# Will this change to a Trainium2 kernel pass its check?

The kernel runs 3 model parts in a row (falcon3, mt5d, qwen306) on the 8 cores of one Trainium2 chip. It is written with Tile and Bass and kept as a source tree under src/, which a build step joins into one file. The check builds it, runs it in the instruction-level simulator with the race detector on, and compares the outputs with a reference. The source before the change passes.

## The change

~~~diff
--- a/src/mt5d/ffn.py
+++ b/src/mt5d/ffn.py
@@ -5,7 +5,7 @@
 from src.mt5d.config import DIM, HALVES
 def gain(k, n):
     return k.c.col("mt5d_g_m").unsqueeze(3).to_broadcast([128, 3, 2, n])
-def first(k):
+def first(k, behind):
     p, c = k.m, k.c
     b, u, o = k.bank[1], k.bank[2], k.bank[7]
     split = "p (r m) n -> p r m n"
@@ -19,23 +19,17 @@
     h = k.V.up(k.dve.tensor_tensor(p.l_h[:].rearrange(split, m=2), p.l_x[:].rearrange(split, m=2), gain(k, 16), ALU.mult))
     k.P.wait(sq)
     for i in range(6):
-        mm = k.pe.matmul(k.bank[0][0:16, 0:1], p.l_sq[:, i, :], c.ones[:, 0:1], start=i == 0, stop=i == 5)
-    col = p.small[0:16, 16:17]
-    _, ready = norms.power(k, col, k.bank[0][0:16, 0:1], DIM, k.P.up(mm))
+        mm = k.pe.matmul(k.bank[0][:, 0:16], c.ones[:], p.l_sq[:, i, :], start=i == 0, stop=i == 5)
+    ready = norms.rsqrt(k, p.l_r[:], k.bank[0][:, 0:16], DIM, k.P.up(mm))
+    behind()
     k.P.wait(h, *p.w_in["gate"], *p.w_in["up"])
     for n, w in enumerate(t[:, :, 128 * m:128 * m + 128] for t in (p.gate, p.up) for m in range(2)):
         for j in range(6):
             mm = k.pe.matmul(u[:, 16 * n:16 * n + 16], w[:, j, :], p.l_h[:, j, :], start=n == 0 and j == 0, stop=j == 5, skip_group_check=True)
-    k.A.wait(k.P.up(mm))
-    taken = k.A.up(k.act.copy(p.l_u[:], u[:, 0:64]))
-    k.V.wait(ready)
-    diag = k.V.up(k.dve.tensor_scalar(p.diag[0:16, 0, 0:16], c.ident_f[0:16, 0:16], col, None, ALU.mult))
-    k.P.wait(diag)
-    mm = k.P.up(k.pe.matmul(k.bank[3][:, 0:16], c.ones_f[0:16, :], p.diag[0:16, 0, 0:16], start=True, stop=True))
-    k.V.wait(mm, taken)
+    k.V.wait(k.P.up(mm), ready)
     four = "p (i n) -> p i n"
-    r = k.bank[3][:, 0:16].unsqueeze(1).to_broadcast([128, 4, 16])
-    k.A.wait(k.V.up(k.dve.tensor_tensor(p.l_g[:].rearrange(four, i=4), p.l_u[:].rearrange(four, i=4), r, ALU.mult)))
+    r = p.l_r[:].unsqueeze(1).to_broadcast([128, 4, 16])
+    k.A.wait(k.V.up(k.dve.tensor_tensor(p.l_g[:].rearrange(four, i=4), u[:, 0:64].rearrange(four, i=4), r, ALU.mult)))
     k.V.wait(k.A.up(k.act.activation(p.l_act[:], p.l_g[:, 0:32], ACT.Gelu_apprx_tanh)))
     hid = k.V.up(k.dve.tensor_tensor(p.l_hid[:].rearrange("p m n -> p (m n)"), p.l_act[:], p.l_g[:, 32:64], ALU.mult))
     k.P.wait(hid, *p.w_in["down"])
--- a/src/mt5d/load.py
+++ b/src/mt5d/load.py
@@ -17,11 +17,11 @@
     dst = getattr(k.m, "w" + name)
     src = k.ins["mt5d_w_" + name][:, ds(k.head * 128, 128)].rearrange("(p kt) n -> p kt n", kt=6)
     k.m.w_in["w" + name] = [k.w.load(dst, dst[:], src)]
-def attentions(k):
-    for n in ("q", "k", "v", "cq"):
-        head_columns(k, n)
+def source(k):
     memory(k)
     memory_columns(k, "ck")
     memory_columns(k, "cv")
-    plain(k, "wo", "w_o")
+def heads(k):
+    for n in ("q", "k", "v", "cq"):
+        head_columns(k, n)
 
--- a/src/mt5d/plan.py
+++ b/src/mt5d/plan.py
@@ -1,11 +1,11 @@
 from src.common.arena import BF16, F32
-from src.common.stages import F_DOWN, F_DOWN2, F_FFN, F_FFN2, F_FRONT, M_CO, M_CROSS, M_FFN, M_MID, M_OUT, M_QKV, M_SELF, Q_ATT, Q_FFN, Q_OUT, Q_QKV
+from src.common.stages import F_DOWN, F_DOWN2, F_FFN, F_FFN2, F_FRONT, F_WO2, M_CO, M_CROSS, M_FFN, M_MID, M_OUT, M_QKV, M_SELF, Q_ATT, Q_FFN, Q_OUT, Q_QKV
 class Plan:
     def __init__(self, a):
         self.w_in = {}
-        A = a.region("A", 24, 15)
-        self.mem = A.take("m_mem", [128, 5, 768], BF16, (F_FFN, M_CROSS))
-        self.memT = A.take("m_memT", [128, 6, 640], BF16, (F_DOWN, M_CROSS))
+        C = a.region("C", 16)
+        self.mem = C.take("m_mem", [128, 5, 768], BF16, (F_FRONT, F_WO2))
+        self.memT = C.take("m_memT", [128, 6, 640], BF16, (F_FRONT, F_WO2))
         A = a.region("A", 0, 24)
         self.wo = A.take("m_wo", [128, 6, 768], BF16, (F_FFN, M_CROSS))
         self.wco = A.take("m_wco", [128, 6, 768], BF16, (M_QKV, M_FFN))
@@ -31,7 +31,7 @@
         self.hid = B.take("m_hid", [128, 2, 192], BF16, (M_FFN, Q_FFN))
         self.l_x = B.take("m_l_x", [128, 6, 16], F32, (M_FFN, M_FFN))
         self.l_sq, self.l_h = (B.take("m_l_" + n, [128, 6, 16], BF16, (M_FFN, M_FFN)) for n in ("sq", "h"))
-        self.l_u, self.l_g = (B.take("m_l_" + n, [128, 64], F32, (M_FFN, M_FFN)) for n in "ug")
+        self.l_r, self.l_g = (B.take("m_l_" + n, [128, w], F32, (M_FFN, M_FFN)) for n, w in (("r", 16), ("g", 64)))
         self.l_act = B.take("m_l_act", [128, 32], F32, (M_FFN, M_FFN))
         self.l_hid = B.take("m_l_hid", [128, 2, 16], BF16, (M_FFN, M_FFN))
         self.g = [B.take(f"m_g{i}", [128, 2, 192], F32, (M_FFN, Q_FFN)) for i in range(2)]
--- a/src/qwen306/plan.py
+++ b/src/qwen306/plan.py
@@ -1,12 +1,12 @@
 from src.common.arena import BF16, F32
-from src.common.stages import F_FFN2, M_CO, M_FFN, M_OUT, Q_ATT, Q_FFN, Q_OUT, Q_QKV
+from src.common.stages import F_FFN2, M_CO, M_FFN, M_OUT, M_SELF, Q_ATT, Q_FFN, Q_OUT, Q_QKV
 class Plan:
     def __init__(self, a):
         self.w_in = {}
         B = a.region("B1")
         self.v_past = B.take("q_v_past", [128, 16, 4, 128], BF16, (F_FFN2 + 1, Q_ATT))
         self.k_rows = B.take("q_k_rows", [128, 16, 4, 128], BF16, (F_FFN2 + 1, Q_QKV))
-        self.kT = a.region("A", 24).take("q_kT", [128, 16, 512], BF16, (M_CO, Q_ATT))
+        self.kT = a.region("A", 24).take("q_kT", [128, 16, 512], BF16, (M_SELF, Q_ATT))
         C = a.region("C")
         self.gate, self.up = (C.take("q_" + n, [128, 8, 384], BF16, (M_FFN, Q_FFN)) for n in ("gate", "up"))
         self.sum1 = a.region("X").take("q_sum1", [128, 8, 128], BF16, (M_CO, Q_OUT))
--- a/src/schedule.py
+++ b/src/schedule.py
@@ -27,7 +27,7 @@
         k.sp_rank = k.sp.partition_id()
         k.head = k.sp_rank % m_config.ACTIVE
         load.wo(k)
-        load.gate_up(k, 0, "gate")
+        m_load.source(k)
         k.c.make_rest(k)
         front.run(k)
     attention.send(k, 0)
@@ -37,18 +37,21 @@
     with Section(k):
         k.c.turn_cols(k, k.bank[6])
         front.own_x(k)
-        warm(k, 4, 11)
+        memory.turn(k, range(5), (0, 4, 7, 2, 5))
     for t in range(2):
         with Section(k):
             if t == 0:
                 k.w.hold_sent(p.mix[1])
+                load.gate_up(k, 0, "gate")
                 load.gate_up(k, 0, "up", 0, 1)
             wo.run(k, t)
         wo.send(k, t)
     with Section(k):
         wo.squares(k)
         wo.residual(k)
-        warm(k, 4, 14)
+        memory.keys(k, (4, 7))
+        memory.values(k, 3, 0, 4, k.A, k.act.copy)
+        memory.values(k, 6, 4, 5, k.V, k.dve.tensor_copy)
     wo.send_squares(k)
     wo.send_residual(k)
     with Section(k):
@@ -64,7 +67,9 @@
         ffn.finish(k, lambda: tables(k, SILU))
         down.first(k)
         down.product(k, (4, 5))
-        m_load.attentions(k)
+        m_load.heads(k)
+        load.down(k, 1, 4)
+        m_load.plain(k, "wo", "w_o")
     down.send(k)
 def mt5d(k):
     p = k.m
@@ -72,20 +77,19 @@
         qkv.gained(k, ("wq", "wk", "wv"), "mt5d_g_a")
         qkv.gained(k, ("wcq",), "mt5d_g_c")
         down.others(k, 6)
+        down.product(k, (6,))
     with Section(k):
         tables(k, LN_EXP)
         p.norm.square(p.y0[:], reduce.add_up(k, 0, 4))
-        memory.turn(k, (0, 1), (7, 0))
+        down.product(k, (8,), by_dve=True)
     qkv.send(k)
     with Section(k):
         k.w.hold(p.norm.factors(k.bank[5]))
-        load.down(k, 1, 4)
-        memory.turn(k, (2, 3, 4), (1, 2, 3))
+        q_load.keys(k, 0, 8)
+        down.product(k, (9,))
     qkv.send_factors(k)
     with Section(k):
-        memory.keys(k, (4, 7))
-        memory.values(k, 6, 0, 4, k.A, k.act.copy)
-        memory.values(k, 2, 4, 5, k.V, k.dve.tensor_copy)
+        down.product(k, (7, 10))
     with Section(k):
         m_attention.run(k)
         k.w.hold(p.mix_in)
@@ -93,10 +97,11 @@
         m_load.paired(k, "gate", "w_gate")
         m_load.paired(k, "up", "w_up")
         m_load.plain(k, "down", "w_down")
-        q_load.keys(k, 0, 8)
+        load.down(k, 2, 4)
     m_attention.send(k, 0)
     with Section(k):
-        down.product(k, (6, 7, 8, 9))
+        k.turner.run(k, 10, (0, 1, 2, 3))
+        down.product(k, (11,))
         reduce.copy(k)
         q_attention.zeros(k)
         q_qkv.gains(k)
@@ -105,15 +110,14 @@
         k.w.hold(p.mix_in)
         q_load.front(k, "q")
         q_load.front(k, "kv")
-        load.down(k, 2, 4)
+        q_load.values(k, 0, 2)
     m_attention.send(k, 1)
     with Section(k):
-        tables(k, GELU)
-        down.product(k, (10, 11))
         k.turner.run(k, 6, (4, 5, 6))
+        down.product(k, (12, 13))
     with Section(k):
-        k.w.hold(m_ffn.first(k))
-        q_load.values(k, 0, 8)
+        k.w.hold(m_ffn.first(k, lambda: tables(k, GELU)))
+        q_load.values(k, 2, 8)
     m_ffn.send_next(k)
     with Section(k):
         m_ffn.stream(k, (4, 5, 6), 0, 3)
@@ -125,7 +129,6 @@
     with Section(k):
         tables(k, LN_EXP)
         q_load.rest(k)
-        k.turner.run(k, 10, (0, 1, 2))
     with Section(k):
         q_qkv.take_x(k, 4)
         warm(k, 7, 4)
@@ -140,7 +143,7 @@
     with Section(k):
         k.w.hold_sent(p.part[0])
         q_load.plain(k, "down", "w_down")
-        down.product(k, (12, 13, 14, 15))
+        down.product(k, (14, 15))
     down.send_rest(k, 160, 368)
     with Section(k):
         m_reduce.run(k, (4, 5))
~~~

## Review

The diff reorders src/schedule.py heavily: memory.turn, down.product, load.down and q_load calls move between sections. In which sections of that file do the moved calls stand, up to line 80?

~~~text
$ cat -n src/schedule.py | sed -n '1,80p'
1	from src.common.consts import Consts
2	from src.common.exchange import Exchange
3	from src.common.kernel import Kernel
4	from src.common.lines import Section
5	from src.common.norms import Columns
6	from src.common.warm import warm
7	from src.falcon3 import attention, down, ffn, front, load, plan, reduce, wo
8	from src.mt5d import attention as m_attention, config as m_config, cross, ffn as m_ffn, load as m_load, memory, plan as m_plan, qkv, reduce as m_reduce
9	from src.qwen306 import attention as q_attention, cache, config as q_config, ffn as q_ffn, load as q_load, plan as q_plan, qkv as q_qkv
10	LN_EXP, SILU, GELU = "natural_log_exp_and_others", "silu_and_others", "gelu_apprx_tanh_and_others"
11	def tables(k, name):
12	    k.act.preload_act_table_set(name)
13	def falcon3(k):
14	    p = k.f
15	    with Section(k):
16	        tables(k, LN_EXP)
17	        k.w.depth = 6
18	        load.x(k)
19	        k.c.make(k)
20	        load.gain(k)
21	        load.turn_rows(k)
22	        k.c.load(k)
23	        k.rank = k.pool.partition_id()
24	        load.own_x(k)
25	        k.c.load_core(k)
26	        load.qkv(k)
27	        k.sp_rank = k.sp.partition_id()
28	        k.head = k.sp_rank % m_config.ACTIVE
29	        load.wo(k)
30	        load.gate_up(k, 0, "gate")
31	        k.c.make_rest(k)
32	        front.run(k)
33	    attention.send(k, 0)
34	    with Section(k):
35	        attention.second(k)
36	    attention.send(k, 1)
37	    with Section(k):
38	        k.c.turn_cols(k, k.bank[6])
39	        front.own_x(k)
40	        warm(k, 4, 11)
41	    for t in range(2):
42	        with Section(k):
43	            if t == 0:
44	                k.w.hold_sent(p.mix[1])
45	                load.gate_up(k, 0, "up", 0, 1)
46	            wo.run(k, t)
47	        wo.send(k, t)
48	    with Section(k):
49	        wo.squares(k)
50	        wo.residual(k)
51	        warm(k, 4, 14)
52	    wo.send_squares(k)
53	    wo.send_residual(k)
54	    with Section(k):
55	        k.w.hold_sent(p.x1g[1])
56	        k.w.depth = 4
57	        load.gate_up(k, 0, "up", 1, 2)
58	        load.gate_up(k, 1)
59	        ffn.start(k)
60	        for group in (2, 3):
61	            load.gate_up(k, group)
62	        load.down(k, 0, 4)
63	        k.w.depth = 6
64	        ffn.finish(k, lambda: tables(k, SILU))
65	        down.first(k)
66	        down.product(k, (4, 5))
67	        m_load.attentions(k)
68	    down.send(k)
69	def mt5d(k):
70	    p = k.m
71	    with Section(k):
72	        qkv.gained(k, ("wq", "wk", "wv"), "mt5d_g_a")
73	        qkv.gained(k, ("wcq",), "mt5d_g_c")
74	        down.others(k, 6)
75	    with Section(k):
76	        tables(k, LN_EXP)
77	        p.norm.square(p.y0[:], reduce.add_up(k, 0, 4))
78	        memory.turn(k, (0, 1), (7, 0))
79	    qkv.send(k)
80	    with Section(k):
~~~

Lines 15 to 79 show where the old falcon3 sections and memory.turn stood; the remaining moved calls lie past line 80. In the same src/schedule.py, which sections around the mt5d and qwen306 hunks of the diff hold down.product, q_load.keys, q_load.values and turner.run?

~~~text
$ cat -n src/schedule.py | sed -n '80,159p'
80	    with Section(k):
81	        k.w.hold(p.norm.factors(k.bank[5]))
82	        load.down(k, 1, 4)
83	        memory.turn(k, (2, 3, 4), (1, 2, 3))
84	    qkv.send_factors(k)
85	    with Section(k):
86	        memory.keys(k, (4, 7))
87	        memory.values(k, 6, 0, 4, k.A, k.act.copy)
88	        memory.values(k, 2, 4, 5, k.V, k.dve.tensor_copy)
89	    with Section(k):
90	        m_attention.run(k)
91	        k.w.hold(p.mix_in)
92	        m_load.plain(k, "wco", "w_co")
93	        m_load.paired(k, "gate", "w_gate")
94	        m_load.paired(k, "up", "w_up")
95	        m_load.plain(k, "down", "w_down")
96	        q_load.keys(k, 0, 8)
97	    m_attention.send(k, 0)
98	    with Section(k):
99	        down.product(k, (6, 7, 8, 9))
100	        reduce.copy(k)
101	        q_attention.zeros(k)
102	        q_qkv.gains(k)
103	    with Section(k):
104	        cross.run(k)
105	        k.w.hold(p.mix_in)
106	        q_load.front(k, "q")
107	        q_load.front(k, "kv")
108	        load.down(k, 2, 4)
109	    m_attention.send(k, 1)
110	    with Section(k):
111	        tables(k, GELU)
112	        down.product(k, (10, 11))
113	        k.turner.run(k, 6, (4, 5, 6))
114	    with Section(k):
115	        k.w.hold(m_ffn.first(k))
116	        q_load.values(k, 0, 8)
117	    m_ffn.send_next(k)
118	    with Section(k):
119	        m_ffn.stream(k, (4, 5, 6), 0, 3)
120	        m_ffn.rest(k, (4, 5, 6))
121	    m_ffn.send(k)
122	    down.send_rest(k, 0, 160)
123	def qwen306(k):
124	    p = k.q
125	    with Section(k):
126	        tables(k, LN_EXP)
127	        q_load.rest(k)
128	        k.turner.run(k, 10, (0, 1, 2))
129	    with Section(k):
130	        q_qkv.take_x(k, 4)
131	        warm(k, 7, 4)
132	        q_qkv.run(k, 4, 5, 6, 3)
133	        warm(k, 7, 5)
134	        q_attention.scores(k, 4, 5, 6)
135	        warm(k, 7, 7)
136	        q_attention.turned(k, 4, 5, 6)
137	        q_attention.mixed(k, 4)
138	        q_ffn.parts(k, p.wo, p.mix, 2, 2, p.part[0], p.mix_in, p.w_in["wo"])
139	    q_ffn.send(k, p.sum1, p.part[0])
140	    with Section(k):
141	        k.w.hold_sent(p.part[0])
142	        q_load.plain(k, "down", "w_down")
143	        down.product(k, (12, 13, 14, 15))
144	    down.send_rest(k, 160, 368)
145	    with Section(k):
146	        m_reduce.run(k, (4, 5))
147	    y1_in = m_reduce.send(k)
148	    with Section(k):
149	        p.x_in = q_ffn.total(k, p.sum1, 5, p.x, p.x0)
150	        p.norm.begin(p.x[:], "qwen306_g_m", p.x_in, p.h)
151	        warm(k, 7, 3)
152	        factor = p.norm.factors(k.bank[6])
153	        tables(k, SILU)
154	    with Section(k):
155	        hid = q_ffn.hidden(k, factor, 0)
156	    with Section(k):
157	        q_ffn.parts(k, p.down, p.hid, 3, 2, p.part[1], hid, p.w_in["down"])
158	        warm(k, 7, 8)
159	    sum2_in = k.x.to_first(p.sum2[:], lambda r: p.sum2[:, r, :], p.part[1][:])
~~~

Lines 80 to 143 show the old order: keys load at 96, products 6 to 9 at 99, 10 and 11 at 112, 12 to 15 at 143, values load at 116. The diff moves down.product earlier and splits it, and adds by_dve. In src/falcon3/down.py, which banks, weights and waits does each product number use?

~~~text
$ cat -n src/falcon3/down.py | sed -n '1,62p'
1	from src.common.tokens import pairs
2	from src.falcon3.config import DOWN, MT5
3	def move(k, i, b, full, by_dve=False):
4	    p = k.f
5	    line, copy = (k.V, k.dve.tensor_copy) if i % 2 or by_dve else (k.A, k.act.copy)
6	    line.wait(full)
7	    for at, n in ((0, 24), (24, 8)) if i >= MT5 else ((0, 24),):
8	        src = b[:, 8 * at:8 * at + 8 * n].rearrange("p (s n) -> p s n", s=8)
9	        last = copy(p.part[1][:, :, 32 * (i - MT5) + at:32 * (i - MT5) + at + n] if i >= MT5 else p.part[0][:, :, 24 * i:24 * i + 24], src)
10	    p.bank_free[i % 4] = line.up(last)
11	def matmul(k, i, j):
12	    p, n = k.f, 256 if i >= MT5 else 192
13	    part = next(g for g in range(3) if i < DOWN[g + 1])
14	    k.P.wait(p.hid_in[j], p.down_in[part][j])
15	    return k.pe.matmul(k.bank[i % 4][:, 0:n], p.down[part][:, j, pairs(i - DOWN[part])], p.hid[:, j, 0:n], start=j == 0, stop=j == 7)
16	def others(k, bank):
17	    p, b = k.f, k.bank[bank]
18	    for i in range(MT5):
19	        for j in range(8):
20	            mm = k.pe.matmul(b[:, 64 * i:64 * i + 64], p.down[0][:, j, pairs(i)], p.hid[:, j, 192:256], start=i == 0 and j == 0, stop=j == 7,
21	                             skip_group_check=True)
22	    k.A.wait(k.P.up(mm))
23	    out = p.part[1][:, :, 320:368].rearrange("p s (i n) -> p s i n", i=MT5)
24	    k.A.up(k.act.copy(out, b[:, 0:384].rearrange("p (i s n) -> p s i n", i=MT5, s=8)))
25	def first(k):
26	    p = k.f
27	    k.P.wait(*(p.bank_free[i] for i in range(4)))
28	    for j in range(8):
29	        for i in range(4):
30	            mm = matmul(k, i, j)
31	            if j == 7:
32	                move(k, i, k.bank[i], k.P.up(mm))
33	def product(k, tiles, by_dve=False):
34	    p = k.f
35	    for i in tiles:
36	        k.P.wait(p.bank_free[i % 4])
37	        for j in range(8):
38	            mm = matmul(k, i, j)
39	        move(k, i, k.bank[i % 4], k.P.up(mm), by_dve)
40	def send(k):
41	    k.x.scatter(k.f.part_in[0][:], k.f.part[0][:], "R p S f -> S p R f")
42	def send_rest(k, lo, hi):
43	    k.x.scatter(k.f.part_in[1][:, :, lo:hi], k.f.part[1][:, :, lo:hi], "R p S f -> S p R f")
~~~

Lines 3 to 39 show down.product putting tile i on bank i%4, ordered by P.wait(bank_free[i%4]), and copied by V for odd i or by_dve. Hazards so far: banks 0 to 3 shared with memory.turn and turner, down loads over live tiles, and the new stages in the plan hunks. Where does src/falcon3/plan.py place down, part and hid?

~~~text
$ cat -n src/falcon3/plan.py | sed -n '1,70p'
1	from src.common.arena import BF16, F32
2	from src.falcon3.config import DOWN
3	from src.common.stages import F_ATT, F_DOWN, F_FFN, F_FFN2, F_FRONT, F_WO, F_WO2, M_CO, M_FFN, M_MID, M_OUT, M_QKV, M_SELF, Q_FFN, Q_OUT
4	EARLY = (F_FRONT, F_FRONT)
5	class Plan:
6	    def __init__(self, a):
7	        self.ffn_in = {}
8	        A = a.region("A")
9	        self.x_rows = A.take("f_x_rows", [128, 2, 2048], BF16, EARLY)
10	        self.xT = A.take("f_xT", [128, 16, 256], BF16, EARLY)
11	        self.wq, self.wk, self.wv = (A.take(f"f_w{n}", [128, 16, 256], BF16, EARLY) for n in "qkv")
12	        self.wo = A.take("f_wo", [128, 16, 256], BF16, (F_FRONT, F_WO2))
13	        B = a.region("B0"), a.region("B1")
14	        self.gate, self.up = ([r.take(f"f_{n}{g}", [128, 4, 1024], BF16, (F_FRONT, F_FFN)) for g in range(4)] for r, n in zip(B, ("gate", "up")))
15	        C = a.region("C")
16	        self.down_in = [[], [], []]
17	        self.down = [C.take(f"f_down{i}", [128, 8, 128 * (DOWN[i + 1] - DOWN[i])], BF16, (F_FFN, M_CO)) for i in range(3)]
18	        self.x_gained = a.region("C").take("f_x_gained", [128, 2, 256], F32, (F_FRONT, F_WO2))
19	        E = a.region("E")
20	        self.mix_all = [E.take(f"f_mix_all{t}", [128, 8, 256], BF16, (F_ATT, F_WO2)) for t in range(2)]
21	        self.x1_all = [E.take(f"f_x1_all{t}", [128, 8, 256], BF16, (F_WO, F_FFN2)) for t in range(2)]
22	        self.x1_own = E.take("f_x1_own", [128, 8, 64], BF16, (F_WO2, Q_FFN))
23	        self.ssq_all = E.take("f_ssq_all", [8, 256], F32, (F_WO, F_FFN))
24	        self.part_in = [a.region(r, at).take(f"f_part_in{i}", [128, 8, n], BF16, live) for i, (r, at, n, live) in enumerate((
25	            ("E", 0, 144, (F_DOWN, M_QKV)), ("A", 40, 368, (M_CO, Q_FFN))))]
26	        self.part = [a.region("E", 8 + 2.25 * i).take(f"f_part{i}", [128, 8, n], BF16, (F_DOWN, last)) for i, (n, last) in enumerate((
27	            (144, M_SELF), (368, Q_FFN)))]
28	        self.junk = a.region("E", 8).take("f_junk", [128, 2048], BF16, EARLY)
29	        S = a.region("S", 0, 8)
30	        self.q, self.k, self.v = (S.take(f"f_{n}", [128, 2, 256], BF16, (F_FRONT, F_ATT)) for n in "qkv")
31	        self.mix = [S.take(f"f_mix{t}", [128, 256], BF16, (F_ATT, F_WO2)) for t in range(2)]
32	        self.x_ownT = S.take("f_x_ownT", [128, 2, 256], BF16, (F_FRONT, F_WO2))
33	        self.rbc = S.take("f_rbc", [128, 256], F32, (F_FRONT, F_FFN2))
34	        self.small = S.take("f_small", [128, 16], F32, (F_FRONT, F_FFN))
35	        F = a.region("S", 8, 9)
36	        self.t1, self.t2 = (F.take(f"f_t{i}", [128, 2, 256], F32, EARLY) for i in (1, 2))
37	        self.tables = F.take("f_tables", [128, 2, 256], F32, EARLY)
38	        self.cos_rows, self.sin_rows = (F.take(f"f_{n}_rows", [128, 2, 128], BF16, EARLY) for n in ("cos", "sin"))
39	        self.diag = F.take("f_diag", [128, 2, 128], F32, EARLY)
40	        self.gain, self.gain_raw = F.take("f_gain", [128, 16], F32, EARLY), F.take("f_gain_raw", [128, 16], BF16, EARLY)
41	        W = a.region("S", 8, 8)
42	        self.x1f = [W.take(f"f_x1f{t}", [128, 2, 128], F32, (F_WO, F_FFN)) for t in range(2)]
43	        self.x1g = [W.take(f"f_x1g{t}", [128, 256], BF16, (F_WO, F_FFN)) for t in range(2)]
44	        self.sq = [W.take(f"f_sq{t}", [128, 256], BF16, (F_WO, F_WO2)) for t in range(2)]
45	        self.x1b = W.take("f_x1b", [128, 8, 64], BF16, (F_WO, F_FFN))
46	        self.ssq = W.take("f_ssq", [1, 256], F32, (F_WO, F_FFN))
47	        self.diag2 = W.take("f_diag2", [128, 2, 128], F32, (F_WO, F_FFN))
48	        T = a.region("S", 17, 4)
49	        self.p = [T.take(f"f_p{t}", [128, 256], BF16, (F_ATT, F_ATT)) for t in range(2)]
50	        self.pT = [T.take(f"f_pT{t}", [128, 2, 128], BF16, (F_ATT, F_ATT)) for t in range(2)]
51	        self.plain = a.region("S", 20).take("f_plain", [128, 2, 256], BF16, EARLY)
52	        self.x_own = a.region("S", 19).take("f_x_own", [128, 2, 256], BF16, (F_FRONT, F_ATT))
53	        self.hid = a.region("S", 0).take("f_hid", [128, 8, 256], BF16, (F_FFN, M_CO))
54	        self.act = [a.region("S", 4 + 3 * t).take(f"f_act{t}", [128, 256], F32, (F_FFN, F_FFN2)) for t in range(2)]
55	        self.glu = [a.region("S", 16 + 2 * t).take(f"f_glu{t}", [128, 2, 256], F32, (F_FFN, F_FFN2)) for t in range(2)]
56	        Y = a.region("S", 8, 5)
57	        self.y0T = Y.take("f_y0T", [128, 16, 32], BF16, (F_DOWN, Q_OUT))
58	        self.y0r = Y.take("f_y0r", [32, 2048], BF16, (M_OUT, Q_OUT))
~~~

The diff changes stage ranges of m_mem, m_memT and q_kT. Those take calls depend on region bounds and stage numbers. Which regions and stages do the take and region calls in src name for the tiles?

~~~text
$ grep -rnE '\.take\(|\.region\(|^(F|M|Q)_.*=|^[A-Z_0-9, ]+= *range|DOWN *=|MT5 *=|def (take|region)|raise|SIZE' src
src/qwen306/plan.py:6:        B = a.region("B1")
src/qwen306/plan.py:7:        self.v_past = B.take("q_v_past", [128, 16, 4, 128], BF16, (F_FFN2 + 1, Q_ATT))
src/qwen306/plan.py:8:        self.k_rows = B.take("q_k_rows", [128, 16, 4, 128], BF16, (F_FFN2 + 1, Q_QKV))
src/qwen306/plan.py:9:        self.kT = a.region("A", 24).take("q_kT", [128, 16, 512], BF16, (M_CO, Q_ATT))
src/qwen306/plan.py:10:        C = a.region("C")
src/qwen306/plan.py:11:        self.gate, self.up = (C.take("q_" + n, [128, 8, 384], BF16, (M_FFN, Q_FFN)) for n in ("gate", "up"))
src/qwen306/plan.py:12:        self.sum1 = a.region("X").take("q_sum1", [128, 8, 128], BF16, (M_CO, Q_OUT))
src/qwen306/plan.py:13:        self.sum2 = a.region("B0", 29.5).take("q_sum2", [128, 8, 128], BF16, (M_CO, Q_OUT))
src/qwen306/plan.py:14:        A = a.region("A")
src/qwen306/plan.py:15:        self.wq = A.take("q_wq", [128, 8, 256], BF16, (M_CO, Q_OUT))
src/qwen306/plan.py:16:        self.wk = A.take("q_wk", [128, 8, 128], BF16, (M_CO, Q_OUT))
src/qwen306/plan.py:17:        self.wv = A.take("q_wv", [128, 8, 128], BF16, (M_CO, Q_OUT))
src/qwen306/plan.py:18:        self.wo = A.take("q_wo", [128, 2, 1024], BF16, (M_OUT, Q_OUT))
src/qwen306/plan.py:19:        self.down = A.take("q_down", [128, 3, 1024], BF16, (M_OUT, Q_OUT))
src/qwen306/plan.py:20:        E = a.region("E", 0, 8)
src/qwen306/plan.py:22:        self.qpad = E.take("q_qpad", [128, 16, 32], BF16, live)
src/qwen306/plan.py:23:        self.qrow = E.take("q_qrow", [128, 4, 32], BF16, live)
src/qwen306/plan.py:24:        self.x = E.take("q_x", [128, 8, 16], F32, live)
src/qwen306/plan.py:25:        self.x0 = E.take("q_x0", [128, 8, 16], BF16, live)
src/qwen306/plan.py:26:        self.h = E.take("q_h", [128, 8, 16], BF16, live)
src/qwen306/plan.py:27:        self.sq = E.take("q_sq", [128, 8, 16], BF16, live)
src/qwen306/plan.py:28:        self.r = E.take("q_r", [128, 16], F32, live)
src/qwen306/plan.py:29:        self.col = E.take("q_col", [16, 1], F32, live)
src/qwen306/plan.py:31:            E.take("q_" + n, [128, 48], F32, live) for n in ("u", "usq", "ur", "t", "gain", "gain_cos"))
src/qwen306/plan.py:32:        self.inv = E.take("q_inv", [128, 32], F32, live)
src/qwen306/plan.py:33:        self.k = E.take("q_k", [128, 16], BF16, live)
src/qwen306/plan.py:34:        self.v = E.take("q_v", [16, 128], BF16, live)
src/qwen306/plan.py:35:        self.s2 = E.take("q_s2", [128, 16], F32, live)
src/qwen306/plan.py:36:        self.small = E.take("q_small", [128, 8], F32, live)
src/qwen306/plan.py:37:        self.p = E.take("q_p", [128, 528], BF16, live)
src/qwen306/plan.py:38:        self.pT = E.take("q_pT", [128, 5, 32], BF16, live)
src/qwen306/plan.py:39:        self.mix = E.take("q_mix", [128, 2, 16], BF16, live)
src/qwen306/plan.py:40:        self.part = [E.take(f"q_part{i}", [128, 128], BF16, live) for i in range(2)]
src/qwen306/plan.py:41:        self.g = E.take("q_g", [128, 2, 48], F32, live)
src/qwen306/plan.py:42:        self.act = E.take("q_act", [128, 48], F32, live)
src/qwen306/plan.py:43:        self.hid = E.take("q_hid", [128, 3, 16], BF16, live)
src/qwen306/plan.py:44:        S = a.region("S", 13, 5)
src/qwen306/plan.py:45:        self.y2T = S.take("q_y2T", [128, 8, 16], BF16, (Q_FFN, Q_OUT))
src/qwen306/plan.py:46:        self.y2r = S.take("q_y2r", [16, 1024], BF16, (Q_FFN, Q_OUT))
src/qwen306/qkv.py:5:def take_x(k, A):
(152 lines in all)
~~~

The falcon3 plan puts down tiles at C from 0 and hid at S 0, both until M_CO; line 9 of src/qwen306/plan.py puts kT at A 24. The grep gave no arena rule. In src/mt5d/plan.py, where do the memory columns, the turned memory, the keys and the values lie, and from which stage?

~~~text
$ cat -n src/mt5d/plan.py | sed -n '1,62p'
1	from src.common.arena import BF16, F32
2	from src.common.stages import F_DOWN, F_DOWN2, F_FFN, F_FFN2, F_FRONT, M_CO, M_CROSS, M_FFN, M_MID, M_OUT, M_QKV, M_SELF, Q_ATT, Q_FFN, Q_OUT, Q_QKV
3	class Plan:
4	    def __init__(self, a):
5	        self.w_in = {}
6	        A = a.region("A", 24, 15)
7	        self.mem = A.take("m_mem", [128, 5, 768], BF16, (F_FFN, M_CROSS))
8	        self.memT = A.take("m_memT", [128, 6, 640], BF16, (F_DOWN, M_CROSS))
9	        A = a.region("A", 0, 24)
10	        self.wo = A.take("m_wo", [128, 6, 768], BF16, (F_FFN, M_CROSS))
11	        self.wco = A.take("m_wco", [128, 6, 768], BF16, (M_QKV, M_FFN))
12	        self.x = A.take("m_x", [128, 6, 192], F32, (M_MID, Q_FFN))
13	        self.sq = a.region("A", 45.75).take("m_sq", [128, 6, 192], BF16, (M_MID, M_FFN))
14	        self.h = a.region("E", 8).take("m_h", [128, 6, 192], BF16, (M_MID, Q_FFN))
15	        D = a.region("D")
16	        for n in ("wck", "wcv", "wq", "wk", "wv", "wcq"):
17	            setattr(self, n, D.take("m_" + n, [128, 6, 128], BF16, (F_FRONT, M_CROSS)))
18	        self.ck = D.take("m_ck", [128, 640], BF16, (F_FRONT, M_CROSS))
19	        self.cv = D.take("m_cv", [128, 5, 128], BF16, (F_FRONT, M_CROSS))
20	        B = a.region("B0")
21	        self.gate = B.take("m_gate", [128, 6, 256], BF16, (F_FFN2, Q_FFN))
22	        self.up = B.take("m_up", [128, 6, 256], BF16, (F_FFN2, Q_FFN))
23	        self.down = B.take("m_down", [128, 2, 768], BF16, (F_FFN2, Q_FFN))
24	        self.y0_all = B.take("m_y0_all", [128, 8, 144], BF16, (M_QKV, M_CROSS))
25	        self.r_all = B.take("m_r_all", [128, 8, 24], F32, (M_QKV, M_FFN))
26	        self.mix_all = [t.take(f"m_mix_all{i}", [128, 8, 192], BF16, (M_SELF, M_FFN)) for i, t in enumerate((B, D))]
27	        self.part_in = B.take("m_part_in", [128, 8, 144], BF16, (M_FFN, Q_OUT))
28	        self.next_in = B.take("m_next_in", [128, 8, 96], BF16, (M_FFN, Q_QKV))
29	        self.part = B.take("m_part", [128, 8, 6, 24], BF16, (M_SELF, Q_OUT))
30	        self.next = B.take("m_next", [128, 6, 16], BF16, (M_FFN, Q_ATT))
31	        self.hid = B.take("m_hid", [128, 2, 192], BF16, (M_FFN, Q_FFN))
32	        self.l_x = B.take("m_l_x", [128, 6, 16], F32, (M_FFN, M_FFN))
33	        self.l_sq, self.l_h = (B.take("m_l_" + n, [128, 6, 16], BF16, (M_FFN, M_FFN)) for n in ("sq", "h"))
34	        self.l_u, self.l_g = (B.take("m_l_" + n, [128, 64], F32, (M_FFN, M_FFN)) for n in "ug")
35	        self.l_act = B.take("m_l_act", [128, 32], F32, (M_FFN, M_FFN))
36	        self.l_hid = B.take("m_l_hid", [128, 2, 16], BF16, (M_FFN, M_FFN))
37	        self.g = [B.take(f"m_g{i}", [128, 2, 192], F32, (M_FFN, Q_FFN)) for i in range(2)]
38	        self.act = [B.take(f"m_act{i}", [128, 192], F32, (M_FFN, Q_FFN)) for i in range(2)]
39	        S = a.region("S", 4, 4)
40	        live = (F_DOWN2, Q_FFN)
41	        self.y0 = S.take("m_y0", [128, 6, 24], BF16, live)
42	        self.ysq = S.take("m_ysq", [128, 6, 24], BF16, live)
43	        self.r = S.take("m_r", [128, 24], F32, live)
44	        self.small = S.take("m_small", [128, 24], F32, live)
45	        self.qk = S.take("m_qk", [128, 2, 192], BF16, live)
46	        self.mix = S.take("m_mix", [128, 192], BF16, live)
47	        self.inv = S.take("m_inv", [128, 192], F32, live)
48	        self.memT_in, self.cv_in = [], []
49	        S = a.region("S", 13, 8)
50	        self.vT = S.take("m_vT", [128, 192], BF16, (M_QKV, M_SELF))
51	        self.v = S.take("m_v", [128, 2, 128], BF16, (M_QKV, M_SELF))
52	        self.p = [S.take(f"m_p{g}", [128, n], BF16, (M_SELF, M_SELF)) for g, n in enumerate((128, 128, 192))]
53	        self.pT = [S.take(f"m_pT{g}", [128, n, 128], BF16, (M_SELF, M_SELF)) for g, n in enumerate((1, 1, 2))]
54	        S = a.region("S", 13, 8)
55	        self.cp = [S.take(f"m_cp{g}", [128, 640], BF16, (M_CROSS, M_CROSS)) for g in range(3)]
56	        self.cpT = [S.take(f"m_cpT{g}", [128, 5, 128], BF16, (M_CROSS, M_CROSS)) for g in range(3)]
57	        S = a.region("S", 16, 5)
58	        self.diag = S.take("m_diag", [128, 2, 128], F32, (M_FFN, M_OUT))
59	        self.y1T = S.take("m_y1T", [128, 6, 24], BF16, (M_OUT, Q_OUT))
60	        self.y1r = S.take("m_y1r", [24, 768], BF16, (M_OUT, Q_OUT))
~~~

The plan hunks use stages F_FRONT, F_WO2, M_SELF and M_CROSS. What are the order of the F stages, the region sizes and starts, and the checks in src/common?

~~~text
$ grep -rnE 'F_FRONT|REGIONS|assert|raise|DOWN =|DOWN,|MT5 =|bank_free|hold\(|hold_sent\(|kT|k_rows|y0r|turner|\.free|def region|def take|self\.stage|ranges|"A":' src
src/schedule.py:44:                k.w.hold_sent(p.mix[1])
src/schedule.py:55:        k.w.hold_sent(p.x1g[1])
src/schedule.py:81:        k.w.hold(p.norm.factors(k.bank[5]))
src/schedule.py:91:        k.w.hold(p.mix_in)
src/schedule.py:105:        k.w.hold(p.mix_in)
src/schedule.py:113:        k.turner.run(k, 6, (4, 5, 6))
src/schedule.py:115:        k.w.hold(m_ffn.first(k))
src/schedule.py:128:        k.turner.run(k, 10, (0, 1, 2))
src/schedule.py:141:        k.w.hold_sent(p.part[0])
src/schedule.py:178:    k.turner = cache.Turner(k)
src/qwen306/plan.py:8:        self.k_rows = B.take("q_k_rows", [128, 16, 4, 128], BF16, (F_FFN2 + 1, Q_QKV))
src/qwen306/plan.py:9:        self.kT = a.region("A", 24).take("q_kT", [128, 16, 512], BF16, (M_CO, Q_ATT))
src/qwen306/attention.py:17:            mm = k.pe.matmul(b[32 * j:32 * j + 32, :], p.qpad[:, 4 * j + i, :], p.kT[:, 4 * j + i, :], start=i == 0, stop=i == 3)
src/qwen306/cache.py:11:            k.P.wait(free.get(bank), p.w_in["k_rows"][b // 2])
src/qwen306/cache.py:13:                full = k.pe.transpose(ps[:, 128 * t:128 * t + 128], p.k_rows[:, b, t, :], k.c.ident[:])
src/qwen306/cache.py:16:            free[bank] = line.up(copy(p.kT[:, b, :], ps[:, 0:512]))
src/qwen306/load.py:15:    past(k, "k_rows", "qwen306_k_past", lo, hi)
src/qwen306/qkv.py:5:def take_x(k, A):
src/common/stages.py:1:F_FRONT, F_ATT, F_WO, F_WO2, F_FFN, F_FFN2, F_DOWN, F_DOWN2 = range(8)
src/common/arena.py:3:REGIONS = {"K": 7, "A": 48, "B0": 32, "B1": 32, "C": 32, "D": 15, "E": 18, "S": 21, "X": 2.5}
src/common/arena.py:13:        self.nc, self.total = nc, int(sum(REGIONS.values()) * KIB)
src/common/arena.py:21:        assert at % 32 == 0 and end <= self.total, (name, at, end)
src/common/arena.py:24:            assert apart, f"{name} {at}..{end} {live} meets {other} {lo}..{hi} {span}"
src/common/arena.py:29:    def region(self, name, at=0.0, size=None):
src/common/arena.py:30:        names = list(REGIONS)
src/common/arena.py:31:        start = int(sum(REGIONS[n] for n in names[:names.index(name)]) * KIB)
src/common/arena.py:32:        end = start + int(REGIONS[name] * KIB)
src/common/arena.py:38:    def take(self, name, shape, dtype, live):
src/common/arena.py:41:        assert self.at <= self.end, f"{name}: region over by {self.at - self.end}"
src/common/lines.py:69:                assert not getattr(c, "open", None), f"{c.name}: no mark behind the uses of {c.open}"
src/common/stream.py:19:    def hold(self, *marks):
src/common/stream.py:21:    def hold_sent(self, tensor):
src/common/consts.py:4:from src.common.stages import END, F_FRONT
src/common/consts.py:6:LIFE = (F_FRONT, END)
src/common/exchange.py:15:        self.free = list(self.cc.sems)
src/common/exchange.py:17:        sem = self.free.pop(0)
src/common/exchange.py:30:        sem = self.free.pop(0)
src/mt5d/plan.py:2:from src.common.stages import F_DOWN, F_DOWN2, F_FFN, F_FFN2, F_FRONT, M_CO, M_CROSS, M_FFN, M_MID, M_OUT, M_QKV, M_SELF, Q_ATT, Q_FFN, Q_OUT, Q_QKV
src/mt5d/plan.py:8:        self.memT = A.take("m_memT", [128, 6, 640], BF16, (F_DOWN, M_CROSS))
src/mt5d/plan.py:17:            setattr(self, n, D.take("m_" + n, [128, 6, 128], BF16, (F_FRONT, M_CROSS)))
(68 lines in all)
~~~

The mt5d plan now puts memory at C 16, under falcon3 down tiles from F_FFN on, and REGIONS gives C 32. The grep showed cache.py:11 waiting on free.get(bank) for turner.run, which now takes banks 0 to 3 just before product 11 on bank 3. Where does that free come from, and does it join bank_free?

~~~text
$ cat -n src/qwen306/cache.py | sed -n '1,30p'
1	from src.common.arena import BF16
2	class Turner:
3	    def __init__(self, k):
4	        self.next = 0
5	    def run(self, k, count, banks):
6	        p, free = k.q, {}
7	        for i in range(count):
8	            b, bank = self.next, banks[i % len(banks)]
9	            self.next += 1
10	            ps = k.bank[bank].bitcast(BF16)
11	            k.P.wait(free.get(bank), p.w_in["k_rows"][b // 2])
12	            for t in range(4):
13	                full = k.pe.transpose(ps[:, 128 * t:128 * t + 128], p.k_rows[:, b, t, :], k.c.ident[:])
14	            line, copy = (k.A, k.act.copy) if b % 5 in (1, 3) else (k.V, k.dve.tensor_copy)
15	            line.wait(k.P.up(full))
16	            free[bank] = line.up(copy(p.kT[:, b, :], ps[:, 0:512]))
17	        return list(free.values())
~~~

The grep listed src/common/lines.py:69 as a check of marks behind Section. Other hazards are load.down(1) over memT and bank 3 shared by turner and product. What do Section and the up and wait marks do at the start and end of a section?

~~~text
$ cat -n src/common/lines.py | sed -n '1,80p'
1	class Counter:
2	    def __init__(self, k, name):
3	        self.k, self.sem, self.n, self.base, self.clocks = k, k.tc.alloc_semaphore(name), 0, 0, {}
4	        k.counters.append(self)
5	    def up(self, ins, by=1, line=None):
6	        ins.then_inc(self.sem, by)
7	        self.n += by
8	        self.clocks[self.n] = dict(line.seen)
9	        return self, self.n
10	def implies(mark, other):
11	    (who, n), (c, m) = mark, other
12	    return n >= m if who is c else who.clocks[n].get(c, 0) >= m
13	class Line(Counter):
14	    def __init__(self, k, eng, name):
15	        super().__init__(k, name)
16	        self.eng, self.seen, self.name, self.open = eng, {}, name, set()
17	    def up(self, ins):
18	        mark = super().up(ins, 1, self)
19	        for touched in self.open:
20	            self.k.section.touch(mark, *touched)
21	        self.open = set()
22	        return mark
23	    def wait(self, *marks):
24	        for m in marks:
25	            if m is None:
26	                continue
27	            who, n = m
28	            if n > who.base and n > self.seen.get(who, 0):
29	                self.eng.wait_ge(who.sem, n - who.base)
30	                for c, v in (*who.clocks[n].items(), (who, n)):
31	                    self.seen[c] = max(v, self.seen.get(c, 0))
32	class Engine:
33	    def __init__(self, line):
34	        self.line = line
35	    def __getattr__(self, name):
36	        method, line = getattr(self.line.eng, name), self.line
37	        def call(*args, **kw):
38	            named = (("out" if i == 0 else "", a) for i, a in enumerate(args))
39	            for key, a in (*named, *kw.items()):
40	                if hasattr(a, "tensor"):
41	                    line.open.add((a.tensor.name, key in ("out", "accum_out")))
42	            return method(*args, **kw)
43	        return call
44	class Section:
45	    def __init__(self, k):
46	        self.k, self.done, self.last = k, {}, {}
47	    def __enter__(self):
48	        for c in self.k.counters:
49	            c.base = c.n
50	        self.body = self.k.tc.tile_critical(done=self.done)
51	        self.body.__enter__()
52	        self.k.section = self
53	        return self
54	    def touch(self, mark, name, writes):
55	        who, n = mark
56	        self.last.setdefault((name, writes), {})[who] = n
57	    def marks(self, name):
58	        found = dict(self.last.get((name, True), {}))
59	        if not (found and name in self.k.arena.constants):
60	            for who, n in self.last.get((name, False), {}).items():
61	                found[who] = max(n, found.get(who, 0))
62	        found = list(found.items())
63	        return [m for m in found if not any(implies(o, m) for o in found if o is not m)]
64	    def __exit__(self, *exc):
65	        if exc[0] is None:
66	            for c in self.k.counters:
67	                if c.n > c.base:
68	                    self.done[c.sem, c.n - c.base] = []
69	                assert not getattr(c, "open", None), f"{c.name}: no mark behind the uses of {c.open}"
70	            for name in dict.fromkeys(name for name, _ in self.last):
71	                for who, n in self.marks(name):
72	                    self.done.setdefault((who.sem, n - who.base), []).append(self.k.arena.tensors[name][:])
73	        self.k.section = None
74	        return self.body.__exit__(*exc)
~~~

Turner.run keeps free as a local dict, and Line.wait skips marks at or below the base of the section. Product 11 follows the turns of ten rows there, four transposes each, with rows 3 and 7 on bank 3. Where in src are bank_free, down_in, hid_in, DOWN and MT5 set, and could any of them order product 11?

~~~text
$ grep -rnE 'bank_free|down_in|hid_in|\bDOWN\b|\bMT5\b|Turner|turner' src
src/schedule.py:113:        k.turner.run(k, 6, (4, 5, 6))
src/schedule.py:128:        k.turner.run(k, 10, (0, 1, 2))
src/schedule.py:178:    k.turner = cache.Turner(k)
src/qwen306/cache.py:2:class Turner:
src/falcon3/down.py:2:from src.falcon3.config import DOWN, MT5
src/falcon3/down.py:7:    for at, n in ((0, 24), (24, 8)) if i >= MT5 else ((0, 24),):
src/falcon3/down.py:9:        last = copy(p.part[1][:, :, 32 * (i - MT5) + at:32 * (i - MT5) + at + n] if i >= MT5 else p.part[0][:, :, 24 * i:24 * i + 24], src)
src/falcon3/down.py:10:    p.bank_free[i % 4] = line.up(last)
src/falcon3/down.py:12:    p, n = k.f, 256 if i >= MT5 else 192
src/falcon3/down.py:13:    part = next(g for g in range(3) if i < DOWN[g + 1])
src/falcon3/down.py:14:    k.P.wait(p.hid_in[j], p.down_in[part][j])
src/falcon3/down.py:15:    return k.pe.matmul(k.bank[i % 4][:, 0:n], p.down[part][:, j, pairs(i - DOWN[part])], p.hid[:, j, 0:n], start=j == 0, stop=j == 7)
src/falcon3/down.py:18:    for i in range(MT5):
src/falcon3/down.py:23:    out = p.part[1][:, :, 320:368].rearrange("p s (i n) -> p s i n", i=MT5)
src/falcon3/down.py:24:    k.A.up(k.act.copy(out, b[:, 0:384].rearrange("p (i s n) -> p s i n", i=MT5, s=8)))
src/falcon3/down.py:27:    k.P.wait(*(p.bank_free[i] for i in range(4)))
src/falcon3/down.py:36:        k.P.wait(p.bank_free[i % 4])
src/falcon3/reduce.py:3:from src.falcon3.config import MT5, OUT
src/falcon3/reduce.py:8:        k.V.wait(added(k, b[:, 0:144], lambda s: p.part_in[0][:, s, :], x1[:, 0:MT5, 0:24]))
src/falcon3/reduce.py:10:    added(k, b[:, 0:320], lambda s: p.part_in[1][:, s, 0:320], x1[:, MT5:OUT, :])
src/falcon3/reduce.py:11:    k.V.wait(added(k, b[:, 320:368], lambda s: p.part_in[1][:, s, 320:368], x1[:, 0:MT5, 24:32], first=False))
src/falcon3/reduce.py:12:    k.dve.tensor_copy(p.y0T[:, MT5:OUT, :], b[:, 0:320].rearrange("p (i n) -> p i n", n=32))
src/falcon3/reduce.py:13:    return k.V.up(k.dve.tensor_copy(p.y0T[:, 0:MT5, 24:32], b[:, 320:368].rearrange("p (i n) -> p i n", n=8)))
src/falcon3/reduce.py:15:    k.G.up(k.pool.tensor_copy(k.f.y0T[:, 0:MT5, 0:24], k.m.y0[:]))
src/falcon3/config.py:5:MT5 = 6
src/falcon3/config.py:6:DOWN = (0, 6, 12, 16)
src/falcon3/plan.py:2:from src.falcon3.config import DOWN
src/falcon3/plan.py:16:        self.down_in = [[], [], []]
src/falcon3/plan.py:17:        self.down = [C.take(f"f_down{i}", [128, 8, 128 * (DOWN[i + 1] - DOWN[i])], BF16, (F_FFN, M_CO)) for i in range(3)]
src/falcon3/ffn.py:26:    last = p.hid_in[m - 2] if m >= 2 else None
src/falcon3/ffn.py:31:    p.bank_free[m] = scaled
src/falcon3/ffn.py:48:    p.hid_in, p.bank_free, p.rows = [], {}, []
src/falcon3/ffn.py:70:                    p.hid_in.append(close(k, m - 1, acts[m - 1]))
src/falcon3/ffn.py:71:    p.hid_in.append(close(k, 7, acts[7]))
src/falcon3/load.py:2:from src.falcon3.config import DOWN
src/falcon3/load.py:45:    lo, hi = DOWN[part:part + 2]
src/falcon3/load.py:49:        p.down_in[part] += n * [k.w.load(p.down[part], p.down[part][:, j:j + n, :], src[:, j:j + n, :])]
~~~

The second hazard is load.down(1), whose tile f_down1 at C 12 to 24 lies over mem and the start of memT, and nothing read yet shows how a weight load is ordered behind other engines. The grep pointed to hold at line 19 of src/common/stream.py. What do load, hold and hold_sent wait for?

~~~text
$ cat -n src/common/stream.py | sed -n '1,50p'
1	from src.common.lines import Counter
2	DEPTH = 6
3	class Stream:
4	    def __init__(self, k):
5	        self.k, self.line = k, k.S
6	        self.slots = [Counter(k, f"w{i}") for i in range(DEPTH)]
7	        self.depth, self.marks, self.held = 4, [], []
8	    def load(self, tensor, dst, src):
9	        slot = self.slots[len(self.marks) % DEPTH]
10	        self.line.wait((slot, slot.n))
11	        if len(self.marks) >= self.depth:
12	            self.line.wait(self.marks[-self.depth])
13	        mark = slot.up(self.line.eng.dma_start(out=dst, in_=src), 16, self.line)
14	        self.marks.append(mark)
15	        for touched in ((tensor.name, True), *self.held):
16	            self.k.section.touch(mark, *touched)
17	        self.held = []
18	        return mark
19	    def hold(self, *marks):
20	        self.line.wait(*marks)
21	    def hold_sent(self, tensor):
22	        sp = self.line.eng
23	        sp.clobber_nop([sp.lower_ap(tensor[:])])
24	        self.held.append((tensor.name, True))
25	class Batch:
26	    def __init__(self, k, name, line):
27	        self.k, self.count, self.tensors, self.line = k, Counter(k, name), set(), line
28	    def load(self, tensor, dst, src):
29	        self.count.up(self.line.eng.dma_start(out=dst, in_=src), 16, self.line)
30	        self.tensors.add(tensor.name)
31	    def close(self):
32	        mark = (self.count, self.count.n)
33	        for name in self.tensors:
34	            self.k.section.touch(mark, name, True)
35	        return mark
~~~

The memory calls moved into falcon3 sections by the diff, with turn on banks 0, 4, 7, 2, 5 and values on 3 and 6. In src/mt5d/memory.py, which engines read memT and which waits order the banks and memT?

~~~text
$ cat -n src/mt5d/memory.py | sed -n '1,50p'
1	from src.common.arena import BF16
2	def turn(k, tiles, banks):
3	    p, c = k.m, k.c
4	    k.P.wait(*p.w_in["mem"])
5	    for t, bank in zip(tiles, banks):
6	        b = k.bank[bank].bitcast(BF16)
7	        for j in range(6):
8	            full = k.pe.transpose(b[:, 128 * j:128 * j + 128], p.mem[:, t, j::6], c.ident[:])
9	        line, copy = (k.A, k.act.copy) if t % 2 else (k.V, k.dve.tensor_copy)
10	        line.wait(k.P.up(full))
11	        p.memT_in.append(line.up(copy(p.memT[:, :, 128 * t:128 * t + 128], b[:, 0:768].rearrange("p (j n) -> p j n", j=6))))
12	def keys(k, banks):
13	    p = k.m
14	    k.P.wait(*p.memT_in, *p.w_in["wck"])
15	    for bank, lo, hi, line, copy in ((banks[0], 0, 512, k.V, k.dve.tensor_copy), (banks[1], 512, 640, k.A, k.act.copy)):
16	        b = k.bank[bank]
17	        for j in range(6):
18	            mm = k.pe.matmul(b[:, 0:hi - lo], p.wck[:, j, :], p.memT[:, j, lo:hi], start=j == 0, stop=j == 5)
19	        line.wait(k.P.up(mm))
20	        line.up(copy(p.ck[:, lo:hi], b[:, 0:hi - lo]))
21	def values(k, bank, lo, hi, line, copy):
22	    p, b = k.m, k.bank[bank]
23	    k.P.wait(*p.memT_in, *p.w_in["wcv"])
24	    for t in range(lo, hi):
25	        for j in range(6):
26	            mm = k.pe.matmul(b[:, 128 * (t - lo):128 * (t - lo) + 128], p.memT[:, j, 128 * t:128 * t + 128], p.wcv[:, j, :],
27	                             start=t == lo and j == 0, stop=j == 5, skip_group_check=True)
28	    line.wait(k.P.up(mm))
29	    p.cv_in.append(line.up(copy(p.cv[:, lo:hi, :], b[:, 0:128 * (hi - lo)].rearrange("p (t n) -> p t n", n=128))))
~~~

No line shown joins Turner's free to bank_free, and bank_free is set at down.py:10 and falcon3/ffn.py:31. MT5 is 6 and DOWN is (0, 6, 12, 16). Stream loads wait on slots, depth and held marks; memory.py:18 and 26 read memT on PE. Does the check report product 11's write to bank 3 against Turner's copy?

## Verdict

1. The change moves memory to C 16, advances loads and products, and puts turner.run(k, 10, (0, 1, 2, 3)) directly before down.product(k, (11,)) in one Section.
2. Before, product 11 shared its Section with a turner on banks 4, 5, 6, and the turner on banks 0 to 2 had no product beside it.
3. Now Turner row 7 uses bank 3. As 7 % 5 = 2, cache.py:14 gives its copy to V; the mark goes to the local free. Product 11 also takes bank 3 (11 % 4) and waits for bank_free[3], product 7's mark from an earlier Section, which Line.wait skips as not above the base.
4. Its hid_in and down_in[1] marks are from earlier Sections too. The last P waits are for row 8 on row 4's copy and row 9 on row 5's copy, both V and both before row 7's copy. PE can therefore start product 11 in columns 0 to 255 while V reads the same bytes of bank 3. This weighs most and is a data race.
5. f_down1 spans C 12 to 24 and f_down2 C 24 to 32, over mem (16 to 23.5) and memT (23.5 to 31). Their stages are disjoint, but what orders the loads behind PE's reads was not fully read: open, less weight.
6. Bank use in wo.squares, wo.residual and reduce.add_up was not read: open.

Forecast: data race.

## The check

~~~text
tile_stack_falcon3_mt5d_qwen306.py: 41 modules, 1854 lines
E   concourse.bass_interp.WorkerRaceCondition: Worker process crashed during simulation: 2 (exit code 1), 3 (exit code 1), 4 (exit code 1), 5 (exit code 1), 6 (exit code 1), 7 (exit code 1), 8 (exit code 1)
E   Worker 2 raised bass_rust.PsumBankConflict: PSUM bank conflict (core 1): PE WRITE(bank3) and the earlier DVE READ(bank3) both use PSUM bank 3, partitions 0-31, and nothing orders them: the earlier instruction is DVE instruction #106 and engine PE is only synchronized with DVE instructions through #105. Two engines may not access one 2048-byte PSUM bank within the same 32-partition quadrant at the same time, reads included and whether or not their bytes overlap (here partitions 0-127 on DVE and 0-127 on PE): the bank is one single-ported RAM per partition and the hardware does not arbitrate. On trn2 the NEFF runs to completion and NRT reports TRAINIUM_NC_ERROR_TYPE_PSUM_COLLISION (NRT_EXEC_COMPLETED_WITH_ERR, code 1004), a colliding read can return corrupted data and a colliding Activation or DVE write is mostly dropped; measured for every pairing of a PE write, an Activation read or write and a DVE read or write in one block, clean across quadrants and across banks. Order the two with a semaphore wait, or put them on different banks. (neuron-cc's scheduler fences such pairs, in a
E   Prior Instruction I-2068 : DVE TensorCopy wait:S[act]>=50 out=[dt.bfloat16@timed_kernel/q_kT_239_set+3584:[[8192, 128], [1, 512]]] in=[dt.bfloat16@bank3_set:[[1024, 128], [1, 512]]]  update:S[dve]++1 layer=timed_kernel
E   Current Instruction I-2083 :  PE Matmult out=[dt.float32@bank3_set:[[512, 128], [1, 256]]] in=[dt.bfloat16@timed_kernel/f_hid_168_set:[[2048, 128], [1, 256]], dt.bfloat16@timed_kernel/f_down1_123_set+513:[[6144, 128], [2, 128]]] start_tensor_calc=True stop_tensor_calc=False tile_size=(128, 128) tile_position=(0, 0)  layer=timed_kernel
E   Prior READ AP: PhysicalAccessPattern(ap=[[1024, 128], [1, 512]], offset=0, dtype=dt.bfloat16, dynamic_ap_info=None, memref='bank3', memsetref='bank3_set', shape_register=None, bass_ap=None)
E   Current WRITE AP: PhysicalAccessPattern(ap=[[512, 128], [1, 256]], offset=0, dtype=dt.float32, dynamic_ap_info=None, memref='bank3', memsetref='bank3_set', shape_register=None, bass_ap=None)
E   Prior Instruction Traceback:
E     File "test_sim_stack_falcon3_mt5d_qwen306.py", line 1161, in test_tile_stack_falcon3_mt5d_qwen306
E       _rtest()
E     File "test_sim_stack_falcon3_mt5d_qwen306.py", line 867, in test_tile_stack_falcon3_mt5d_qwen306
E       _ret = tile_stack_falcon3_mt5d_qwen306_kernel(tc, ins, outs)
E     File "src/main.py:6, in tile_stack_falcon3_mt5d_qwen306_kernel
E       schedule__run(tc, ins, outs)
E     File "src/schedule.py:186, in schedule__run
E       schedule__mt5d(k)
E     File "src/schedule.py:103, in schedule__mt5d
E       k.turner.run(k, 10, (0, 1, 2, 3))
E     File "src/qwen306/cache.py:16, in run
E       free[bank] = line.up(copy(p.kT[:, b, :], ps[:, 0:512]))
E     File "src/common/lines.py:42, in call
E       return method(*args, **kw)
E   Current Instruction Traceback:
E     File "test_sim_stack_falcon3_mt5d_qwen306.py", line 1161, in test_tile_stack_falcon3_mt5d_qwen306
E       _rtest()
E     File "test_sim_stack_falcon3_mt5d_qwen306.py", line 867, in test_tile_stack_falcon3_mt5d_qwen306
E       _ret = tile_stack_falcon3_mt5d_qwen306_kernel(tc, ins, outs)
E     File "src/main.py:6, in tile_stack_falcon3_mt5d_qwen306_kernel
E       schedule__run(tc, ins, outs)
E     File "src/schedule.py:186, in schedule__run
E       schedule__mt5d(k)
E     File "src/schedule.py:104, in schedule__mt5d
E       falcon3_down__product(k, (11,))
E     File "src/falcon3/down.py:38, in falcon3_down__product
E       mm = falcon3_down__matmul(k, i, j)
E     File "src/falcon3/down.py:15, in falcon3_down__matmul
E       return k.pe.matmul(k.bank[i % 4][:, 0:n], p.down[part][:, j, common_tokens__pairs(i - falcon3_config__DOWN[part])], p.hid[:, j, 0:n], start=j == 0, stop=j == 7)
E     File "src/common/lines.py:42, in call
E       return method(*args, **kw)
E   (The other workers' errors are in this exception's `raised`, and on stderr.)
1 failed
~~~

## Finding the cause

The message confirms the race: DVE instruction 106, the turner copy from bank 3, against PE writing product 11 there, with PE synchronized with DVE only through 105. Which pairs do the workers in check.log report?

~~~text
$ grep -rnE 'raised bass_rust|RaceCondition|not ordered|nothing orders|conflict' check.log
436:E   concourse.bass_interp.WorkerRaceCondition: Worker process crashed during simulation: 2 (exit code 1), 3 (exit code 1), 4 (exit code 1), 5 (exit code 1), 6 (exit code 1), 7 (exit code 1), 8 (exit code 1)
437:E   Worker 2 raised bass_rust.PsumBankConflict: PSUM bank conflict (core 1): PE WRITE(bank3) and the earlier DVE READ(bank3) both use PSUM bank 3, partitions 0-31, and nothing orders them: the earlier instruction is DVE instruction #106 and engine PE is only synchronized with DVE instructions through #105. Two engi
~~~

The patch should move one turner bank away from bank 3 while keeping four banks. Its neighbours matter: which banks do the other calls of that Section and the sections around it use, and how are the banks allocated?

~~~text
$ grep -rnE 'bank\[|\.bank = |def copy|def zeros|def gains|psum' src
src/schedule.py:38:        k.c.turn_cols(k, k.bank[6])
src/schedule.py:87:        k.w.hold(p.norm.factors(k.bank[5]))
src/schedule.py:155:        factor = p.norm.factors(k.bank[6])
src/qwen306/attention.py:5:def zeros(k):
src/qwen306/attention.py:12:    b, n = k.bank[C], k.bank[A]
src/qwen306/attention.py:30:    t = k.bank[B].bitcast(BF16)
src/qwen306/attention.py:40:    s = k.bank[C]
src/qwen306/attention.py:46:    o = k.bank[A]
src/qwen306/ffn.py:5:    b = k.bank[bank]
src/qwen306/ffn.py:13:    b = k.bank[bank]
src/qwen306/ffn.py:18:    b = k.bank[bank]
src/qwen306/ffn.py:32:        b = k.bank[banks[h]].bitcast(BF16)
src/qwen306/cache.py:10:            ps = k.bank[bank].bitcast(BF16)
src/qwen306/qkv.py:7:    b = k.bank[A]
src/qwen306/qkv.py:12:def gains(k):
src/qwen306/qkv.py:21:    b, v = k.bank[B], k.bank[C]
src/qwen306/qkv.py:24:    mark = p.norm.sums(k.bank[A], column=True)
src/qwen306/qkv.py:35:    s_in = k.V.up(k.dve.tensor_scalar(p.r[:], k.bank[A][:, 0:16], scale / DIM, scale * EPS, ALU.mult, ALU.add))
src/qwen306/qkv.py:37:    k.A.wait(k.A.up(k.act.activation(p.col[:], k.bank[A][0:16, 64:65], ACT.Ln, bias=c.eps[0:16, :], scale=1.0 / DIM)))
src/qwen306/qkv.py:39:    n, r = k.bank[A], k.bank[D]
src/common/products.py:7:            mm = k.pe.matmul(bank[:, at + tokens * i:at + tokens * i + tokens], w[:, j, how(i)], src[:, j, :],
src/common/warm.py:4:        mm = k.pe.matmul(k.bank[bank][:], k.c.zero[:, 0:128], k.c.zero[:], start=True, stop=True)
src/common/arena.py:17:        self.bank = [nc.alloc_psum_tensor(f"bank{i}", [128, 512], F32) for i in range(8)]
src/common/norms.py:17:    mm = k.P.up(k.pe.matmul(bank[:, 0:128], c.ones_f[:], diag[:, t, :], start=True, stop=True))
src/common/norms.py:19:    return k.A.up(k.act.copy(out, bank[:, 0:128]))
src/common/norms.py:40:            mm = k.pe.matmul(bank[:, 0:n], k.c.ones[:], self.sq[:, i, :], start=i == 0, stop=i == self.tiles - 1)
src/common/norms.py:43:                mm = k.pe.matmul(bank[0:n, 64:65], self.sq[:, i, :], k.c.ones[:, 0:1], start=False, stop=i == self.tiles - 1, skip_group_check=True)
src/common/norms.py:49:        done = rsqrt(k, self.factor[:], bank[:, 0:n], self.dim, mark)
src/common/norms.py:51:            done = rsqrt(k, column, bank[0:n, 64:65], self.dim, mark)
src/common/kernel.py:20:        self.bank = self.arena.bank
src/mt5d/reduce.py:5:    b = k.bank[banks[0]]
src/mt5d/reduce.py:8:    b = k.bank[banks[1]].bitcast(BF16)
src/mt5d/cross.py:14:    bank = k.bank[(0, 1, 2, 7)[i]][:, 0:24 * n * len(tiles)]
src/mt5d/cross.py:29:        mm = k.pe.matmul(bank[:, 0:n], p.wcq[:, j, :], p.h[:, j, lo:lo + n], start=j == 0, stop=j == 5)
src/mt5d/cross.py:37:            mm = k.pe.matmul(bank[row:row + n, 0:1], p.sq[:, j, lo:lo + n], k.c.ones[:, 0:1], start=j == 0, stop=j == 5)
src/mt5d/cross.py:44:            mm = k.pe.matmul(k.bank[bank][row:row + n, 0:hi - lo], p.qk[half, 0, token:token + n], p.ck[half, lo:hi], start=True, stop=True)
src/mt5d/cross.py:50:    k.dve.reduce_max(m, k.bank[g][:], X)
src/mt5d/cross.py:51:    last = k.V.up(k.dve.reduce_max(m2, k.bank[3 + g][:, 0:128], X))
src/mt5d/cross.py:60:    softmax.exps(k, p.cp[g][:, 0:512], k.bank[g][:], m, scale, ready)
src/mt5d/cross.py:61:    return softmax.exps(k, p.cp[g][:, 512:640], k.bank[3 + g][:, 0:128], m, scale, ready)
(96 lines in all)
~~~

The changed schedule now stands in src/. Where exactly do the turner and product 11 stand, and what else is in that Section and the ones before and after it?

~~~text
$ cat -n src/schedule.py | sed -n '74,126p'
74	def mt5d(k):
75	    p = k.m
76	    with Section(k):
77	        qkv.gained(k, ("wq", "wk", "wv"), "mt5d_g_a")
78	        qkv.gained(k, ("wcq",), "mt5d_g_c")
79	        down.others(k, 6)
80	        down.product(k, (6,))
81	    with Section(k):
82	        tables(k, LN_EXP)
83	        p.norm.square(p.y0[:], reduce.add_up(k, 0, 4))
84	        down.product(k, (8,), by_dve=True)
85	    qkv.send(k)
86	    with Section(k):
87	        k.w.hold(p.norm.factors(k.bank[5]))
88	        q_load.keys(k, 0, 8)
89	        down.product(k, (9,))
90	    qkv.send_factors(k)
91	    with Section(k):
92	        down.product(k, (7, 10))
93	    with Section(k):
94	        m_attention.run(k)
95	        k.w.hold(p.mix_in)
96	        m_load.plain(k, "wco", "w_co")
97	        m_load.paired(k, "gate", "w_gate")
98	        m_load.paired(k, "up", "w_up")
99	        m_load.plain(k, "down", "w_down")
100	        load.down(k, 2, 4)
101	    m_attention.send(k, 0)
102	    with Section(k):
103	        k.turner.run(k, 10, (0, 1, 2, 3))
104	        down.product(k, (11,))
105	        reduce.copy(k)
106	        q_attention.zeros(k)
107	        q_qkv.gains(k)
108	    with Section(k):
109	        cross.run(k)
110	        k.w.hold(p.mix_in)
111	        q_load.front(k, "q")
112	        q_load.front(k, "kv")
113	        q_load.values(k, 0, 2)
114	    m_attention.send(k, 1)
115	    with Section(k):
116	        k.turner.run(k, 6, (4, 5, 6))
117	        down.product(k, (12, 13))
118	    with Section(k):
119	        k.w.hold(m_ffn.first(k, lambda: tables(k, GELU)))
120	        q_load.values(k, 2, 8)
121	    m_ffn.send_next(k)
122	    with Section(k):
123	        m_ffn.stream(k, (4, 5, 6), 0, 3)
124	        m_ffn.rest(k, (4, 5, 6))
125	    m_ffn.send(k)
126	    down.send_rest(k, 0, 160)
~~~

The log names seven crashed workers and prints the pair of worker 2 alone; lines 103 and 104 stand as the diff had them. No bank line matches the other calls of that Section, reduce.copy, zeros and gains. Do waits order the uses of the banks in the rewritten m_ffn.first?

~~~text
$ cat -n src/mt5d/ffn.py | sed -n '1,55p'
1	from src.common import norms
2	from src.common.kernel import ACT, ALU
3	from src.common.tokens import pairs
4	from src.mt5d import out
5	from src.mt5d.config import DIM, HALVES
6	def gain(k, n):
7	    return k.c.col("mt5d_g_m").unsqueeze(3).to_broadcast([128, 3, 2, n])
8	def first(k, behind):
9	    p, c = k.m, k.c
10	    b, u, o = k.bank[1], k.bank[2], k.bank[7]
11	    split = "p (r m) n -> p r m n"
12	    k.P.wait(*p.w_in["wco"])
13	    full = k.P.up(out.product(k, out.side_by_side(b, 16), p.wco, p.mix_all[1], range(6), 0, 16))
14	    k.V.wait(full)
15	    x_in = k.V.up(k.dve.tensor_tensor(p.l_x[:], b[:, 0:96].rearrange("p (i n) -> p i n", i=6), p.x[:, :, 0:16], ALU.add))
16	    k.A.wait(x_in)
17	    sq = k.A.up(k.act.activation(p.l_sq[:], p.l_x[:], ACT.Square))
18	    k.V.wait(x_in)
19	    h = k.V.up(k.dve.tensor_tensor(p.l_h[:].rearrange(split, m=2), p.l_x[:].rearrange(split, m=2), gain(k, 16), ALU.mult))
20	    k.P.wait(sq)
21	    for i in range(6):
22	        mm = k.pe.matmul(k.bank[0][:, 0:16], c.ones[:], p.l_sq[:, i, :], start=i == 0, stop=i == 5)
23	    ready = norms.rsqrt(k, p.l_r[:], k.bank[0][:, 0:16], DIM, k.P.up(mm))
24	    behind()
25	    k.P.wait(h, *p.w_in["gate"], *p.w_in["up"])
26	    for n, w in enumerate(t[:, :, 128 * m:128 * m + 128] for t in (p.gate, p.up) for m in range(2)):
27	        for j in range(6):
28	            mm = k.pe.matmul(u[:, 16 * n:16 * n + 16], w[:, j, :], p.l_h[:, j, :], start=n == 0 and j == 0, stop=j == 5, skip_group_check=True)
29	    k.V.wait(k.P.up(mm), ready)
30	    four = "p (i n) -> p i n"
31	    r = p.l_r[:].unsqueeze(1).to_broadcast([128, 4, 16])
32	    k.A.wait(k.V.up(k.dve.tensor_tensor(p.l_g[:].rearrange(four, i=4), u[:, 0:64].rearrange(four, i=4), r, ALU.mult)))
33	    k.V.wait(k.A.up(k.act.activation(p.l_act[:], p.l_g[:, 0:32], ACT.Gelu_apprx_tanh)))
34	    hid = k.V.up(k.dve.tensor_tensor(p.l_hid[:].rearrange("p m n -> p (m n)"), p.l_act[:], p.l_g[:, 32:64], ALU.mult))
35	    k.P.wait(hid, *p.w_in["down"])
36	    for j in range(2):
37	        for i in range(6):
38	            mm = k.pe.matmul(o[:, 16 * i:16 * i + 16], p.down[:, j, pairs(i)], p.l_hid[:, j, :], start=i == 0 and j == 0, stop=j == 1,
39	                             skip_group_check=True)
40	    k.V.wait(k.P.up(mm))
41	    return k.V.up(k.dve.scalar_tensor_tensor(p.next[:], p.l_x[:], c.core[:], o[:, 0:96].rearrange("p (i n) -> p i n", i=6), ALU.mult, ALU.add))
42	def stream(k, banks, column, row):
43	    p, c, sq = k.m, k.c, []
44	    for u, bank in enumerate(banks):
45	        b, at = k.bank[bank], slice(2 * u, 2 * u + 2)
46	        k.V.wait(k.P.up(out.product(k, out.side_by_side(b, 192, 2 * u), p.wco, p.mix_all[1], (2 * u, 2 * u + 1), 0, 192)))
47	        x_in = k.V.up(k.dve.tensor_tensor(p.x[:, at, :], b[:, 0:384].rearrange("p (i n) -> p i n", i=2), p.x[:, at, :], ALU.add))
48	        k.A.wait(x_in)
49	        for m in range(2):
50	            h_in = k.act.activation(p.h[:, 2 * u + m, :], p.x[:, 2 * u + m, :], ACT.Copy, scale=c.col("mt5d_g_m")[:, u, m:m + 1])
51	        p.h_in = k.A.up(h_in)
52	        k.G.wait(x_in)
53	        sq.append(k.G.up(k.pool.tensor_tensor(p.sq[:, at, :], p.x[:, at, :], p.x[:, at, :], ALU.mult)))
54	    col, row = k.bank[column], k.bank[row]
55	    k.P.wait(*sq)
~~~

m_ffn.first takes its row factor from norms.rsqrt on bank 0. What does rsqrt read, on which engine, and which mark does it return?

~~~text
$ cat -n src/common/norms.py | sed -n '1,55p'
1	from src.common.consts import EPS
2	from src.common.kernel import ACT, ALU
3	def rsqrt(k, out, total, dim, after):
4	    k.A.wait(after)
5	    k.A.wait(k.A.up(k.act.activation(out, total, ACT.Ln, bias=k.c.eps[0:out.shape[0], :], scale=1.0 / dim)))
6	    return k.A.up(k.act.activation(out, out, ACT.Exp, scale=-0.5))
7	def power(k, out, total, dim, after):
8	    k.V.wait(after)
9	    read = k.V.up(k.dve.tensor_scalar(out, total, 1.0 / dim, EPS, ALU.mult, ALU.add))
10	    k.G.wait(read)
11	    return read, k.G.up(k.pool.tensor_tensor(out, out, k.c.power[0:out.shape[0], 0:out.shape[1]], ALU.pow))
12	def across(k, out, col, diag, bank, t, after):
13	    c = k.c
14	    k.V.wait(after)
15	    d = k.V.up(k.dve.tensor_scalar(diag[:, t, :], c.ident_f[:], col, None, ALU.mult))
16	    k.P.wait(d)
17	    mm = k.P.up(k.pe.matmul(bank[:, 0:128], c.ones_f[:], diag[:, t, :], start=True, stop=True))
18	    k.A.wait(mm)
19	    return k.A.up(k.act.copy(out, bank[:, 0:128]))
20	class Columns:
21	    def __init__(self, k, tiles, tokens, dim, sq, factor):
22	        self.k, self.tiles, self.tokens, self.dim = k, tiles, tokens, dim
23	        self.sq, self.factor, self.read = sq, factor, None
24	    def begin(self, x, gain, after, out):
25	        k = self.k
26	        r = self.tiles // 2
27	        k.V.wait(after)
28	        wide = k.c.col(gain).unsqueeze(3).to_broadcast([128, r, 2, self.tokens])
29	        split = "p (r m) n -> p r m n"
30	        self.ready = k.V.up(k.dve.tensor_tensor(out[:].rearrange(split, m=2), x.rearrange(split, m=2), wide, ALU.mult))
31	        self.square(x, after)
32	    def square(self, x, after):
33	        k = self.k
34	        k.A.wait(after, self.read)
35	        self.squares = k.A.up(k.act.activation(self.sq[:], x, ACT.Square))
36	    def sums(self, bank, column=None):
37	        k, n = self.k, self.tokens
38	        k.P.wait(self.squares)
39	        for i in range(self.tiles):
40	            mm = k.pe.matmul(bank[:, 0:n], k.c.ones[:], self.sq[:, i, :], start=i == 0, stop=i == self.tiles - 1)
41	        if column is not None:
42	            for i in range(self.tiles):
43	                mm = k.pe.matmul(bank[0:n, 64:65], self.sq[:, i, :], k.c.ones[:, 0:1], start=False, stop=i == self.tiles - 1, skip_group_check=True)
44	        self.read = k.P.up(mm)
45	        return self.read
46	    def factors(self, bank, column=None):
47	        k, n = self.k, self.tokens
48	        mark = self.sums(bank, column)
49	        done = rsqrt(k, self.factor[:], bank[:, 0:n], self.dim, mark)
50	        if column is not None:
51	            done = rsqrt(k, column, bank[0:n, 64:65], self.dim, mark)
52	        return done
~~~

In lines 8 to 41 of src/mt5d/ffn.py, with rsqrt for bank 0, each reader of banks 0, 1, 2 and 7 waits for the PE writes it reads, and rsqrt returns an A mark that line 29 waits for, so that rewrite shows no fault. The log shows one pair only. Does moving the turner's fourth bank off bank 3 clear it?

The message names DVE TensorCopy I-2068 (cache.py:16, from schedule.py:103) reading bank 3 and PE Matmult I-2083 (down.py:15, from schedule.py:104) writing it. The change put turner.run(k, 10, (0, 1, 2, 3)) before down.product(k, (11,)) in one Section. Rows 3 and 7 use bank 3, and row 7 is copied by DVE because 7 % 5 is 2. Its mark stays in Turner's local free. Product 11 uses bank 11 % 4 = 3 and waits for bank_free[3], which is product 7's mark from an earlier Section, skipped by Line.wait. The last DVE copy that PE waits for is row 5's, ahead of row 7's, which fits DVE 105 against 106. The bank list at schedule.py:103 set it off.

~~~diff
--- a/src/schedule.py
+++ b/src/schedule.py
@@ -100,7 +100,7 @@
         load.down(k, 2, 4)
     m_attention.send(k, 0)
     with Section(k):
-        k.turner.run(k, 10, (0, 1, 2, 3))
+        k.turner.run(k, 10, (0, 1, 2, 4))
         down.product(k, (11,))
         reduce.copy(k)
         q_attention.zeros(k)
~~~

Product 11 then has bank 3 alone in its Section, and the turner keeps four banks, so this conflict should go. The check likely passes; the order of load.down(1) behind the reads of mem and memT was not fully followed, though the run went past it without a report.

~~~text
tile_stack_falcon3_mt5d_qwen306.py: 41 modules, 1854 lines
Relative error of output 0 in the simulator: 4.505e-03
Relative error of output 1 in the simulator: 7.476e-03
Relative error of output 2 in the simulator: 7.299e-03
1 passed
~~~

## Why

In the changed src/schedule.py, turner.run(k, 10, (0, 1, 2, 3)) stands before down.product(k, (11,)) in one Section, and both use bank 3. Row 7's DVE copy (src/qwen306/cache.py:16) leaves its mark in a free local to Turner.run, while product 11 (src/falcon3/down.py:36) waits for bank_free[3], product 7's mark from an earlier Section, which Line.wait skips. PsumBankConflict reports PE synchronized with DVE through 105 and the bank 3 read as 106. With bank 4 in place of 3 in the Turner's list, and nothing else altered, the check passed.

Here the Turner and down.product keep separate records of when a bank is free: sharing bank 3 within one Section without a wait of product 11 on the Turner's last copy failed, while disjoint banks for the two within a Section held, also before the change.

Read before the verdict: src/schedule.py:1-80, src/schedule.py:80-159, src/falcon3/down.py:1-62, src/falcon3/plan.py:1-70, src/mt5d/plan.py:1-62, src/qwen306/cache.py:1-30, src/common/lines.py:1-80, src/common/stream.py:1-50, src/mt5d/memory.py:1-50.
